# Will this change to a Trainium2 kernel pass its check?

The kernel runs 3 model parts in a row (bitnet, griffin, tinyllama) on the 8 cores of one Trainium2 chip. It is written with Tile and Bass and kept as a source tree under src/, which a build step joins into one file. The check builds it, runs it in the instruction-level simulator with the race detector on, and compares the outputs with a reference. The source before the change passes.

## The change

~~~diff
--- a/src/bitnet/hand_back.py
+++ b/src/bitnet/hand_back.py
@@ -1,6 +1,6 @@
 from src.common.lines import section
 from src.common.tokens import turn_back
-PLAN = {"own": ("work", 0, [64, 5, 256]), "shared": ("work", 2560, [32, 5, 128])}
+PLAN = {"own": ("tail", 8960, [64, 5, 256]), "shared": ("tail", 11520, [32, 5, 128])}
 def landings(f):
     nc = f.nc
     return (nc.dram_tensor("bitnet_own", [8, 64, 5, 256], f.outs[0].dtype, addr_space="Shared"), nc.dram_tensor("bitnet_shared", [8, 32, 5, 128], f.outs[0].dtype, addr_space="Shared"))
--- a/src/common/consts.py
+++ b/src/common/consts.py
@@ -12,6 +12,7 @@
     "eps": ("fix", 2304, [128, 1], F32),
     "one": ("fix", 2336, [128, 1], F32),
     "lnhalf": ("fix", 2368, [128, 1], F32),
+    "zero": ("fix", 6080, [128, 16]),
 }
 EPS = 1e-6
 def make(f):
@@ -30,9 +31,10 @@
             for k in (3, 5, 7):
                 nc.gpsimd.wait_ge(f.pool.sem, n)
                 n = f.pool.up(nc.gpsimd.affine_select(out=c.parity[:, odd, :], in_=c.parity[:, odd, :], pattern=[[0, 128]], compare_op=OP.not_equal, fill=0.0, base=-(k - odd), channel_multiplier=1))
+        f.dve.up(nc.vector.memset(c.zero[:], 0.0))
         f.dve.up(nc.vector.memset(c.eps[:], EPS))
         f.dve.up(nc.vector.memset(c.one[:], 1.0))
         n = f.dve.up(nc.vector.memset(c.lnhalf[:], -0.6931471805599453))
-        s.finish(f.dve, n, c.eps, c.one, c.lnhalf)
+        s.finish(f.dve, n, c.eps, c.one, c.lnhalf, c.zero)
         s.finish(f.pool, f.pool.at, c.ident, c.ones, c.causal, c.ones32, c.parity)
 
--- a/src/common/frame.py
+++ b/src/common/frame.py
@@ -15,5 +15,5 @@
         self.gathers = 0
     def place(self, prefix, table):
         return self.arena.place_all(prefix, table)
-ORDERED = {mybir.EngineType.PE, mybir.EngineType.Activation, mybir.EngineType.DVE, mybir.EngineType.SP}
+ORDERED = {mybir.EngineType.PE, mybir.EngineType.Activation, mybir.EngineType.DVE, mybir.EngineType.Pool}
 
--- /dev/null
+++ b/src/common/warm.py
@@ -0,0 +1,10 @@
+from src.common.lines import section
+def spin(f, s, count, bank):
+    zero, out = f.consts.zero, f.banks[bank]
+    for _ in range(count):
+        inst = f.nc.tensor.matmul(out[:], lhsT=f.consts.ident[:], rhs=zero[:, :1].broadcast_to([128, 512]), start=True, stop=True)
+    s.finish(f.pe, f.pe.up(inst), zero, f.consts.ident, out)
+def wait(f, name, count, bank=7):
+    with section(f, f"warm_{name}") as s:
+        spin(f, s, count, bank)
+
--- a/src/schedule.py
+++ b/src/schedule.py
@@ -2,7 +2,7 @@
 from src.bitnet import loads as bitnet_loads
 from src.bitnet.config import SPEC as BITNET_SPEC
 from src.bitnet.plan import BACK, FRONT, WEIGHTS
-from src.common import consts, vectors
+from src.common import consts, vectors, warm
 from src.common.exchange import gather
 from src.common.frame import ORDERED
 from src.griffin import branches, gates, prepare
@@ -42,6 +42,7 @@
     f.stream.load("bitnet_heads", bitnet_loads.heads(f, w))
     consts.make(f)
     f.ids.read_all()
+    warm.wait(f, "start", 16)
     vectors.turn(f, True)
     lift.run(f, m, w)
     mixed = [t[:] for t in (m.mixG0, m.mixG1, m.mixG2, m.mixG3)]
@@ -63,6 +64,7 @@
         for landing, z in ((b.zG0, b.z0), (b.zG1, b.z1), (b.zG2, b.z2)):
             wire.send(landing[:], z[:], EACH)
         wire.send(b.stats[:], b.row[:1, :], ROW)
+    warm.wait(f, "z", 6)
     low, high = b.remG[:64, 1:9, :], b.remG[64:, 0:8, :]
     with gather(f, [b.hidG0[:], b.hidG1[:], b.hidG2[:], low, high]) as wire:
         gate_up.run(f, b, w, hidden[2:], lower + griffin_loads.gate_r(f, gw))
@@ -71,6 +73,7 @@
         wire.send(low, b.rem[:64, :], EACH)
         wire.send(high, b.rem[:64, :], EACH)
     prepare.run(f, g)
+    warm.wait(f, "hid", 8)
     with gather(f, [g.xG0[:], g.xG1[:], g.stats[:]]) as wire:
         down.run(f, b, w, g, griffin_loads.branches(f, gw) + griffin_loads.gate_i(f, gw))
         wire.send(g.xG0[:], g.z0[:], EACH)
@@ -79,35 +82,40 @@
 def griffin(f, b, g, w, e, t, tw):
     hidden = griffin_loads.hidden(f, w)
     k, v = tiny_loads.past(f, e)
+    warm.wait(f, "x0", 14, bank=6)
     with gather(f, [g.uG0[:], g.uG1[:]]) as wire:
         branches.run(f, g, w, griffin_loads.out(f, w) + hidden[:1])
         wire.send(g.uG0[:], g.u0[:], EACH)
         wire.send(g.uG1[:], g.u1[:], EACH)
-    tiny_prepare.mask(f, e)
     back = f.place("bitnet_back", hand_back.PLAN)
-    own, shared = hand_back.landings(f)
-    with gather(f, [own[:], shared[:]]) as wire:
-        hand_back.turn(f, b, back)
-        wire.send(own[:], back.own[:], WHOLE)
-        wire.send(shared[:], back.shared[:], WHOLE)
+    hand_back.turn(f, b, back)
+    warm.wait(f, "u", 14)
     with gather(f, [g.mG0[:], g.mG1[:]]) as wire:
         gates.run(f, g, w, hidden[1:2] + [k])
         wire.send(g.mG0[:], g.m0[:], EACH)
         wire.send(g.mG1[:], g.m1[:], EACH)
-    hand_back.store(f, own, shared)
+    tiny_prepare.mask(f, e)
+    warm.wait(f, "m", 36)
     with gather(f, [g.zG0[:], g.zG1[:], g.stats[:]]) as wire:
         griffin_mix_out.run(f, g, w, (b.y0, b.y1), hidden[2:])
         wire.send(g.zG0[:], g.zb0[:], EACH)
         wire.send(g.zG1[:], g.zb1[:], EACH)
         wire.send(g.stats[:], g.row[:1, :], ROW)
     tiny_prepare.turn_keys(f, e, (0, 1, 2), (0, 1, 2))
+    own, shared = hand_back.landings(f)
+    with gather(f, [own[:], shared[:]]) as wire:
+        wire.send(own[:], back.own[:], WHOLE)
+        wire.send(shared[:], back.shared[:], WHOLE)
+    warm.wait(f, "z1", 18)
     landings = [x[:] for x in (g.hidG0, g.hidG1, g.hidG2, g.hidG3)]
     with gather(f, landings) as wire:
         griffin_gate_up.run(f, g, w, griffin_loads.down(f, w) + tiny_loads.keys_values(f, tw) + tiny_loads.queries(f, tw))
         for landing, hid in zip(landings, (g.hid0, g.hid1, g.hid2, g.hid3)):
             wire.send(landing, hid[:], EACH)
+    hand_back.store(f, own, shared)
     tiny_prepare.turn_keys(f, e, (3, 4, 5, 6), (1, 2, 3, 5))
     tiny_prepare.rotation(f, t)
+    warm.wait(f, "hid2", 18)
     with gather(f, [t.xG[:], e.stats[:]]) as wire:
         griffin_down.run(f, g, w, e, [v] + tiny_loads.out(f, tw))
         wire.send(t.xG[:], e.z[:], "R p j t -> S p R j t")
@@ -119,6 +127,7 @@
         griffin_back.turn(f, g, back)
         wire.send(own[:], back.own[:], WHOLE)
     tiny_prepare.turn_keys(f, e, (7, 8, 9, 10, 11), (5, 6, 7, 5, 6))
+    warm.wait(f, "x3", 8)
     griffin_back.store(f, own)
 def tinyllama(f, e, t, w):
     t = t.__class__({**vars(t), **vars(e)})
~~~

## Review

The diff moves the hand_back tiles "own" and "shared" from the region "work" to "tail" at 8960 and 11520, and places consts "zero" in "fix" at 6080. Which other tiles of src/ are placed in "tail" or "fix", at which offsets and with which shapes?

~~~text
$ grep -rnE '"(tail|fix)"' src
src/griffin/plan.py:3:    "diag": ("fix", 3200, [128, 2, 4, 128]),
src/griffin/plan.py:5:    "soft": ("fix", 5248, [128, 2], F32),
src/griffin/plan.py:6:    "half_r": ("fix", 5280, [128, 2], F32),
src/griffin/plan.py:7:    "half_i": ("fix", 5312, [128, 2], F32),
src/griffin/plan.py:8:    "bsum": ("fix", 5344, [128, 2], F32),
src/griffin/plan.py:10:    "tmp": ("fix", 5376, [128, 2], F32),
src/griffin/plan.py:24:    "branch": ("tail", 15360, [128, 2, 256], F32),
src/griffin/plan.py:25:    "keep": ("tail", 15360, [128, 2, 256], F32),
src/griffin/plan.py:26:    "rest": ("tail", 17408, [128, 2, 256], F32),
src/griffin/plan.py:27:    "open": ("tail", 19456, [128, 2, 256], F32),
src/griffin/plan.py:39:        PLAN[f"{_n}{_j}"] = ("tail", 15360 + 1024 * (3 * _j + _i), [128, 256], F32)
src/common/arena.py:5:    "fix": 6144,
src/common/arena.py:13:    "tail": 21504,
src/common/consts.py:7:    "ident": ("fix", 0, [128, 128]),
src/common/consts.py:8:    "ones": ("fix", 256, [128, 128]),
src/common/consts.py:9:    "causal": ("fix", 512, [128, 128]),
src/common/consts.py:10:    "ones32": ("fix", 768, [8, 128], F32),
src/common/consts.py:11:    "parity": ("fix", 1280, [8, 2, 128], F32),
src/common/consts.py:12:    "eps": ("fix", 2304, [128, 1], F32),
src/common/consts.py:13:    "one": ("fix", 2336, [128, 1], F32),
src/common/consts.py:14:    "lnhalf": ("fix", 2368, [128, 1], F32),
src/common/vectors.py:5:    "rows": ("fix", 2432, [128, 128]),
src/common/vectors.py:6:    "cols": ("fix", 2688, [128, 40], F32),
src/common/vectors.py:7:    "first_rows": ("fix", 2848, [32, 128]),
src/common/vectors.py:8:    "first_cols": ("fix", 3104, [128, 24], F32),
src/tinyllama/plan.py:3:    "stats": ("fix", 5408, [8, 48], F32),
src/tinyllama/plan.py:4:    "row": ("fix", 5600, [8, 48], F32),
src/tinyllama/plan.py:5:    "z": ("fix", 5792, [128, 2, 48]),
src/tinyllama/plan.py:6:    "mask": ("fix", 5984, [128, 2, 24]),
src/tinyllama/plan.py:10:    "kT": ("tail", 0, [128, 12, 640]),
src/bitnet/plan.py:64:    "wd3": ("tail", 18432, [128, 4, 384]),
src/bitnet/plan.py:70:    WEIGHTS[f"wd{_j}"] = ("tail", 6144 * _j, [128, 8, 384])
~~~

The list shows kT in "tail" from 0, [128, 12, 640], which would cover 8960 and 11520, plus branch, keep, rest, open and wd tiles there; zero at 6080 lies after mask at 5984. How does src/common/arena.py place tiles, and what orders two tiles that share bytes?

~~~text
$ cat -n src/common/arena.py | sed -n '1,60p'
1	from concourse import mybir
2	BF16, F32 = mybir.dt.bfloat16, mybir.dt.float32
3	BYTES = {BF16: 2, F32: 4}
4	SIZES = {
5	    "fix": 6144,
6	    "stem": 28160,
7	    "front": 32768,
8	    "work": 14336,
9	    "wide": 21120,
10	    "side": 16384,
11	    "pair": 16384,
12	    "deep": 34816,
13	    "tail": 21504,
14	    "last": 21184,
15	}
16	def _starts():
17	    out, at = {}, 0
18	    for zone, size in SIZES.items():
19	        out[zone] = at
20	        at += size
21	    return out, at
22	STARTS, TOTAL = _starts()
23	class Arena:
24	    def __init__(self, nc, stack):
25	        self.nc = nc
26	        self.base = (nc.sbuf_base + 31) // 32 * 32
27	        stack.enter_context(nc.sbuf_tensor("arena", [128, TOTAL + 32], mybir.dt.uint8))
28	        self.banks = [nc.alloc_psum_tensor(f"bank{i}", [128, 512], F32) for i in range(8)]
29	    def place(self, name, zone, at, shape, dtype=BF16):
30	        size = BYTES[dtype]
31	        for n in shape[1:]:
32	            size *= n
33	        assert at % 32 == 0 and at + size <= SIZES[zone], f"{name}: {at} + {size} is past the end of {zone}"
34	        return self.nc.alloc_sbuf_tensor_at(name, list(shape), dtype, offset=self.base + STARTS[zone] + at)
35	    def place_all(self, prefix, table):
36	        return Places({name: self.place(f"{prefix}_{name}", *row) for name, row in table.items()})
37	class Places:
38	    def __init__(self, tensors):
39	        self.__dict__.update(tensors)
40	def narrow(bank, cols):
41	    return bank[:, : cols // 2].bitcast(BF16)
~~~

arena.place (lines 29-34) fixes an address by region start plus offset and asserts a 32-byte aligned offset and the region end, so nothing in those lines orders tiles sharing bytes. Following the schedule hunks: in which order do sections stand around hand_back, turn_keys and store, and where is f built and the end written?

~~~text
$ cat -n src/schedule.py | sed -n '18,97p'
18	from src.tinyllama import loads as tiny_loads
19	from src.tinyllama import mix_out as tiny_mix_out
20	from src.tinyllama import prepare as tiny_prepare
21	from src.tinyllama import qkv, residual
22	from src.tinyllama.config import SPEC as TINYLLAMA_SPEC
23	from src.tinyllama.config import TOKENS as LAST
24	from src.tinyllama.plan import EARLY, LATE
25	from src.tinyllama.plan import WEIGHTS as TINYLLAMA_WEIGHTS
26	SPECS = {**BITNET_SPEC, **GRIFFIN_SPEC, **TINYLLAMA_SPEC}
27	EACH = "R p c -> S p R c"
28	ROW = "R p c -> S (R p) c"
29	WHOLE = "R p t c -> S R p t c"
30	def run(f):
31	    m, b, w = f.place("front", FRONT), f.place("back", BACK), f.place("bitnet_w", WEIGHTS)
32	    g, gw = f.place("griffin", GRIFFIN), f.place("griffin_w", GRIFFIN_WEIGHTS)
33	    e, t, tw = f.place("early", EARLY), f.place("late", LATE), f.place("tinyllama_w", TINYLLAMA_WEIGHTS)
34	    f.vectors = f.place("vector", vectors.PLAN)
35	    with f.tc.manual_schedule(engines=ORDERED):
36	        bitnet(f, m, b, w, g, gw)
37	        griffin(f, b, g, gw, e, t, tw)
38	        tinyllama(f, e, t, tw)
39	def bitnet(f, m, b, w, g, gw):
40	    out, hidden, lower = bitnet_loads.out_weights(f, w), bitnet_loads.gate_weights(f, w), bitnet_loads.down_weights(f, w)
41	    f.stream.load("bitnet_tokens", bitnet_loads.tokens(f, m) + [vectors.first_load(f)] + bitnet_loads.tables(f, m), engine=f.nc.scalar)
42	    f.stream.load("bitnet_heads", bitnet_loads.heads(f, w))
43	    consts.make(f)
44	    f.ids.read_all()
45	    vectors.turn(f, True)
46	    lift.run(f, m, w)
47	    mixed = [t[:] for t in (m.mixG0, m.mixG1, m.mixG2, m.mixG3)]
48	    with gather(f, mixed) as wire:
49	        attend.first(f, m, w, bitnet_loads.own_columns(f, m) + out)
50	        rides = ([vectors.rest_load(f)], hidden[:2], [], [])
51	        for i in (1, 2, 3, 4):
52	            if i == 4:
53	                mix_out.early(f, m, w, 0)
54	                mix_out.early(f, m, w, 1)
55	            attend.step(f, m, w, i, rides[i - 1])
56	            wire.send(mixed[i - 1], (m.mix0, m.mix1, m.mix2, m.mix3)[i - 1][:], EACH)
57	    lift.turn_own(f, m)
58	    vectors.turn(f, False)
59	    down.clear_repeats(f, w)
60	    with gather(f, [b.zG0[:], b.zG1[:], b.zG2[:], b.stats[:]]) as wire:
61	        mix_out.early(f, m, w, 2)
62	        mix_out.last(f, m, b, w)
63	        for landing, z in ((b.zG0, b.z0), (b.zG1, b.z1), (b.zG2, b.z2)):
64	            wire.send(landing[:], z[:], EACH)
65	        wire.send(b.stats[:], b.row[:1, :], ROW)
66	    low, high = b.remG[:64, 1:9, :], b.remG[64:, 0:8, :]
67	    with gather(f, [b.hidG0[:], b.hidG1[:], b.hidG2[:], low, high]) as wire:
68	        gate_up.run(f, b, w, hidden[2:], lower + griffin_loads.gate_r(f, gw))
69	        for landing, hid in ((b.hidG0, b.hid0), (b.hidG1, b.hid1), (b.hidG2, b.hid2)):
70	            wire.send(landing[:], hid[:], EACH)
71	        wire.send(low, b.rem[:64, :], EACH)
72	        wire.send(high, b.rem[:64, :], EACH)
73	    prepare.run(f, g)
74	    with gather(f, [g.xG0[:], g.xG1[:], g.stats[:]]) as wire:
75	        down.run(f, b, w, g, griffin_loads.branches(f, gw) + griffin_loads.gate_i(f, gw))
76	        wire.send(g.xG0[:], g.z0[:], EACH)
77	        wire.send(g.xG1[:], g.z1[:], EACH)
78	        wire.send(g.stats[:], g.row[:1, :], ROW)
79	def griffin(f, b, g, w, e, t, tw):
80	    hidden = griffin_loads.hidden(f, w)
81	    k, v = tiny_loads.past(f, e)
82	    with gather(f, [g.uG0[:], g.uG1[:]]) as wire:
83	        branches.run(f, g, w, griffin_loads.out(f, w) + hidden[:1])
84	        wire.send(g.uG0[:], g.u0[:], EACH)
85	        wire.send(g.uG1[:], g.u1[:], EACH)
86	    tiny_prepare.mask(f, e)
87	    back = f.place("bitnet_back", hand_back.PLAN)
88	    own, shared = hand_back.landings(f)
89	    with gather(f, [own[:], shared[:]]) as wire:
90	        hand_back.turn(f, b, back)
91	        wire.send(own[:], back.own[:], WHOLE)
92	        wire.send(shared[:], back.shared[:], WHOLE)
93	    with gather(f, [g.mG0[:], g.mG1[:]]) as wire:
94	        gates.run(f, g, w, hidden[1:2] + [k])
95	        wire.send(g.mG0[:], g.m0[:], EACH)
96	        wire.send(g.mG1[:], g.m1[:], EACH)
97	    hand_back.store(f, own, shared)
~~~

The region placement in src/common/arena.py orders nothing in its printed lines. Which lines of src/common define section, finish, up, the bookkeeping of readers and writers, and the use of ORDERED?

~~~text
$ grep -rnE 'def |class |ORDERED|wait_ge' src/common
src/common/ids.py:1:class Ids:
src/common/ids.py:2:    def __init__(self, nc):
src/common/ids.py:4:    def read_all(self):
src/common/ids.py:7:    def pid(self, engine):
src/common/ids.py:12:    def half(self, engine):
src/common/ids.py:14:    def pair(self, engine):
src/common/tokens.py:2:def turn_back(f, s, chunk, rows, bank, out):
src/common/tokens.py:7:    nc.scalar.wait_ge(f.pe.sem, f.pe.up(inst))
src/common/norm.py:3:def inverse_root(f, out, total, width):
src/common/norm.py:6:        nc.scalar.wait_ge(f.act.sem, f.act.at)
src/common/norm.py:8:    nc.scalar.wait_ge(f.act.sem, at)
src/common/norm.py:10:def squares_row(f, s, groups, row, width, bank, used):
src/common/norm.py:17:            nc.tensor.wait_ge(f.act.sem, counts.pop(0))
src/common/norm.py:20:    nc.scalar.wait_ge(f.pe.sem, n)
src/common/norm.py:24:def spread(f, parts, stats):
src/common/arena.py:16:def _starts():
src/common/arena.py:23:class Arena:
src/common/arena.py:24:    def __init__(self, nc, stack):
src/common/arena.py:29:    def place(self, name, zone, at, shape, dtype=BF16):
src/common/arena.py:35:    def place_all(self, prefix, table):
src/common/arena.py:37:class Places:
src/common/arena.py:38:    def __init__(self, tensors):
src/common/arena.py:40:def narrow(bank, cols):
src/common/lines.py:2:class Line:
src/common/lines.py:3:    def __init__(self, tc, name):
src/common/lines.py:5:    def up(self, inst, by=1):
src/common/lines.py:9:class Section:
src/common/lines.py:10:    def __init__(self):
src/common/lines.py:12:    def finish(self, line, value, *tensors):
src/common/lines.py:15:def section(f, name):
src/common/frame.py:6:class Frame:
src/common/frame.py:7:    def __init__(self, tc, ins, outs, stack):
src/common/frame.py:16:    def place(self, prefix, table):
src/common/frame.py:18:ORDERED = {mybir.EngineType.PE, mybir.EngineType.Activation, mybir.EngineType.DVE, mybir.EngineType.SP}
src/common/stream.py:3:class Stream:
src/common/stream.py:4:    def __init__(self, f):
src/common/stream.py:8:    def issue(self, s, loads, after=None, engine=None):
src/common/stream.py:12:            engine.wait_ge(after[0].sem, after[1])
src/common/stream.py:17:                engine.wait_ge(line.sem, line.at)
src/common/stream.py:23:    def load(self, name, loads, engine=None):
(63 lines in all)
~~~

The schedule (lines 86-97) puts hand_back.turn between mask and gates.run; past keys k are loaded in gates.run, and ORDERED goes to manual_schedule. The list names src/common/lines.py lines 2-15 for Line, Section and section. How do s.finish and section declare dependencies between sections?

~~~text
$ cat -n src/common/lines.py | sed -n '1,40p'
1	from contextlib import contextmanager
2	class Line:
3	    def __init__(self, tc, name):
4	        self.sem, self.at = tc.alloc_semaphore(name), 0
5	    def up(self, inst, by=1):
6	        inst.then_inc(self.sem, by)
7	        self.at += by
8	        return self.at
9	class Section:
10	    def __init__(self):
11	        self.done = {}
12	    def finish(self, line, value, *tensors):
13	        self.done.setdefault((line.sem, value), []).extend(t[:] for t in tensors)
14	@contextmanager
15	def section(f, name):
16	    lines = f.engines + f.stream.ring
17	    for line in lines:
18	        line.at = 0
19	    s = Section()
20	    with f.tc.tile_critical(name=name, done=s.done):
21	        yield s
22	        for line in lines:
23	            if line.at:
24	                s.done.setdefault((line.sem, line.at), [])
~~~

lines.py shows section resets every count at entry and hands done, with the tensors listed by finish, to tile_critical. The diff adds warm.spin writes into bank 7 by default and bank 6 for x0. Which lines of src/ use which PSUM banks, and would an accumulation live across a warm section?

~~~text
$ grep -rnE 'banks|bank\b.*=|bank=|kT\b' src
src/griffin/gates.py:9:        outs = [bank[:, :256] for bank in f.banks[:4]]
src/griffin/gates.py:19:            f.act.up(nc.scalar.activation(out=out[:, j % 2, :], in_=f.banks[j][:, :256], func=ACT.Tanh, bias=half[:, j % 2 : j % 2 + 1], scale=0.5))
src/griffin/gates.py:20:        s.finish(f.act, f.act.at, g.half_r, g.half_i, *f.banks[:4])
src/griffin/down.py:12:        outs = f.banks[0][:, :256], f.banks[4][:, :256]
src/griffin/down.py:24:            s.finish(f.dve, n, f.banks[4 * i], g.x1, y)
src/griffin/down.py:28:        squares_row(f, s, [[(0, t.sq[:, i, :], y[:, TOKENS - NEXT :]) for i, y in enumerate(ys)]], t.row, NEXT, f.banks[5], [t.sq])
src/griffin/mix_out.py:10:        outs = f.banks[4][:, :256], f.banks[5][:, :256]
src/griffin/mix_out.py:20:            s.finish(f.dve, n, f.banks[4 + i], residual[i])
src/griffin/mix_out.py:24:        squares_row(f, s, [[(0, g.sq[:, i, :], g.x1[:, i, :]) for i in (0, 1)]], g.row, 256, f.banks[6], [g.sq])
src/griffin/branches.py:12:        outs = [bank[:, :256] for bank in f.banks[:4]]
src/griffin/branches.py:17:        nc.scalar.wait_ge(f.pe.sem, spread(f, [(f.banks[7][:, :256], c.ones32[:], (0, 256))], g.stats))
src/griffin/branches.py:18:        normed = inverse_root(f, g.rbc[:], f.banks[7][:, :256], WIDTH)
src/griffin/branches.py:20:        s.finish(f.act, normed, f.banks[7], c.eps)
src/griffin/branches.py:29:            n = f.dve.up(nc.vector.tensor_tensor(out=g.branch[:, i, :], in0=f.banks[2 + i][:, :256], in1=g.rbc[:], op=OP.mult))
src/griffin/branches.py:30:            s.finish(f.dve, n, f.banks[2 + i])
src/griffin/branches.py:36:    nc, bank, u = f.nc, f.banks[4 + i], (g.u0, g.u1)[i]
src/griffin/branches.py:38:    n = f.dve.up(nc.vector.tensor_tensor(out=g.p[:, i, 3:259], in0=f.banks[i][:, :256], in1=g.rbc[:], op=OP.mult))
src/griffin/branches.py:39:    s.finish(f.dve, n, f.banks[i])
src/griffin/branches.py:42:        inst = nc.tensor.matmul(bank[:, :256], lhsT=g.diag[:, i, j, :], rhs=g.p[:, i, j : j + 256], start=j == 0, stop=j == 3)
src/griffin/branches.py:46:    n = f.act.up(nc.scalar.activation(out=u[:], in_=bank[:, :256], func=ACT.Identity, bias=g.bsum[:, i : i + 1]))
src/griffin/hand_back.py:9:            turn_back(f, s, y[:], 128, f.banks[1 + i], t.own[:, :, 128 * i : 128 * (i + 1)])
src/griffin/gate_up.py:11:        outs = [bank[:, :256] for bank in f.banks]
src/griffin/gate_up.py:34:    at = f.dve.up(nc.vector.tensor_tensor(out=t[:], in0=f.banks[i][:, :256], in1=g.rbc[:], op=OP.mult))
src/griffin/gate_up.py:37:    at = f.dve.up(nc.vector.tensor_tensor(out=v[:], in0=f.banks[4 + i][:, :256], in1=g.rbc[:], op=OP.mult))
src/griffin/gate_up.py:42:    s.finish(f.dve, at, out, t, gel, v, g.rbc, f.banks[i], f.banks[4 + i])
src/common/tokens.py:4:    view = narrow(bank, 128 * n).rearrange("p (n c) -> p n c", n=n)
src/common/norm.py:18:            inst = nc.tensor.matmul(bank[:1, at : at + sq.shape[1]], lhsT=f.consts.ones[:, :1], rhs=sq, start=i == 0, stop=i == len(group) - 1)
src/common/arena.py:28:        self.banks = [nc.alloc_psum_tensor(f"bank{i}", [128, 512], F32) for i in range(8)]
src/common/frame.py:10:        self.banks = self.arena.banks
src/common/vectors.py:40:    nc, v, bank = f.nc, f.vectors, f.banks[7]
src/tinyllama/mix_out.py:5:    nc, out = f.nc, f.banks[1][:TOKENS, :256]
src/tinyllama/mix_out.py:15:        s.finish(f.dve, f.dve.at, t.y, t.x, f.banks[1])
src/tinyllama/plan.py:10:    "kT": ("tail", 0, [128, 12, 640]),
src/tinyllama/prepare.py:31:def turn_keys(f, t, pairs, banks):
src/tinyllama/prepare.py:34:        for i, (pair, bank) in enumerate(zip(pairs, banks)):
src/tinyllama/prepare.py:37:            view = narrow(f.banks[bank], 640)
src/tinyllama/prepare.py:44:                line, at = f.dve, f.dve.up(nc.vector.tensor_copy(out=t.kT[:, pair, :], in_=view))
src/tinyllama/prepare.py:47:                line, at = f.act, f.act.up(nc.scalar.copy(out=t.kT[:, pair, :], in_=view))
src/tinyllama/prepare.py:48:            freed[bank] = (line.sem, at)
src/tinyllama/prepare.py:49:            s.finish(line, at, t.kT, f.banks[bank])
(103 lines in all)
~~~

turn_keys writes kT per pair (prepare.py lines 44-49); finished banks of griffin and norm never include one held open in the printed lines, though the list cut at 40 of 103. The diff reorders gather around back.own. In src/common/exchange.py, which engine sends, what does gather count, and what marks its reads of back.own done?

~~~text
$ cat -n src/common/exchange.py | sed -n '1,70p'
1	from contextlib import contextmanager
2	GROUP = [list(range(8))]
3	class Wire:
4	    def __init__(self, cc):
5	        self.cc, self.sems = cc, iter(cc.sems)
6	    def send(self, landing, source, pattern):
7	        sem = next(self.sems)
8	        inc = self.cc.remote_dma_broadcast_einops(landing, source, remote_sem=sem, repeat=pattern)
9	        self.cc.wait_inc(sem, inc, acquire=[landing])
10	@contextmanager
11	def gather(f, landings):
12	    f.gathers += 1
13	    with f.tc.collective(replica_groups=GROUP, shared_outs=landings, sems=len(landings), stream=f.gathers % 2) as cc:
14	        yield Wire(cc)
~~~

exchange.py lines 8-14 show sends go through tc.collective on stream f.gathers % 2, with sems and acquire for landings. The frame.py hunk swaps SP for Pool in ORDERED, passed to manual_schedule at schedule.py line 35. Which library lines define manual_schedule, its engines set, and tile_critical's done?

~~~text
$ grep -rnE 'manual_schedule|manual_engines|def tile_critical|def collective' lib/concourse
(library or docs, not printed)
~~~

The search placed manual_schedule at lib/concourse/tile_rust.pyi line 667, collective_wait_slots at 695 and tile_critical at 849. The question left open is what the engine set does: does an engine inside it follow program order, what happens to one left out, and can taking SP out and putting Pool in create a cycle with collective slots?

~~~text
$ cat -n lib/concourse/tile_rust.pyi | sed -n '662,738p'
(library or docs, not printed)
~~~

tile_rust.pyi lines 667-669 give just a signature with an optional engine set and no meaning, so the effect of SP leaving and Pool entering ORDERED stays open. Do the docs say what manual_schedule fixes for the engines in its set, and how tile_critical with done and collective streams order their work?

~~~text
$ grep -rnE 'manual_schedule|tile_critical.*done|done=|stream=|collective.*(slot|order|stream)|program order' docs
(library or docs, not printed)
~~~

02-tile.md lines 147 and 184 say a listed engine issues in written order while data waits are still added, and that done keys finish tiles; slot capacity was not shown. The diff moved back.own out of "work" and its send past gates.run and mix_out. Which griffin tiles lie in "work", and where do those sections write them?

~~~text
$ grep -rnE '"work"|g\.(m0|m1|x1|sq|row|zb0|zb1|h|keep|rest|open)\b|residual|finish\(' src/griffin
src/griffin/gates.py:15:        s.finish(f.pe, f.pe.at, w.wr0, w.wi0, w.wr1, w.wi1, g.uG0, g.uG1)
src/griffin/gates.py:17:            out, half = ((g.keep, g.half_r), (g.open, g.half_i))[j // 2]
src/griffin/gates.py:20:        s.finish(f.act, f.act.at, g.half_r, g.half_i, *f.banks[:4])
src/griffin/gates.py:26:    keep, rest, open_, feed_, trail = (t[:, i, :] for t in (g.keep, g.rest, g.open, g.feed, g.trail))
src/griffin/gates.py:27:    u, m = (g.u0, g.u1)[i], (g.m0, g.m1)[i]
src/griffin/gates.py:47:    s.finish(f.act, n, g.soft, f.consts.lnhalf)
src/griffin/gates.py:48:    s.finish(f.dve, at, u, m, g.keep, g.rest, g.open, g.feed, g.trail, g.side)
src/griffin/down.py:20:        s.finish(f.pe, f.pe.at, *weights, *landed)
src/griffin/down.py:23:            n = f.dve.up(nc.vector.tensor_tensor(out=y[:], in0=outs[i], in1=g.x1[:, i, :], op=OP.add))
src/griffin/down.py:24:            s.finish(f.dve, n, f.banks[4 * i], g.x1, y)
src/griffin/down.py:27:        s.finish(f.act, f.act.at, t.z)
src/griffin/down.py:29:        s.finish(f.act, f.act.at, *ys, f.vectors.cols)
src/griffin/mix_out.py:7:def run(f, g, w, residual, rides):
src/griffin/mix_out.py:16:        s.finish(f.pe, f.pe.at, w.wo0, w.wo1, g.mG0, g.mG1)
src/griffin/mix_out.py:17:        for i, z in enumerate((g.zb0, g.zb1)):
src/griffin/mix_out.py:19:            n = f.dve.up(nc.vector.scalar_tensor_tensor(out=g.x1[:, i, :], in0=outs[i], scalar=col(f, "griffin_b_o", i), in1=residual[i][:, :256], op0=OP.add, op1=OP.add))
src/griffin/mix_out.py:20:            s.finish(f.dve, n, f.banks[4 + i], residual[i])
src/griffin/mix_out.py:22:            n = f.act.up(nc.scalar.activation(out=z[:], in_=g.x1[:, i, :], func=ACT.Copy, scale=col(f, "griffin_g_m", i)))
src/griffin/mix_out.py:23:            s.finish(f.act, n, z)
src/griffin/mix_out.py:24:        squares_row(f, s, [[(0, g.sq[:, i, :], g.x1[:, i, :]) for i in (0, 1)]], g.row, 256, f.banks[6], [g.sq])
src/griffin/mix_out.py:25:        s.finish(f.act, f.act.at, g.x1, f.vectors.cols)
src/griffin/mix_out.py:26:        s.finish(f.dve, f.dve.at, g.x1, f.vectors.cols)
src/griffin/plan.py:11:    "z0": ("work", 4864, [128, 256]),
src/griffin/plan.py:12:    "z1": ("work", 5376, [128, 256]),
src/griffin/plan.py:13:    "sq": ("work", 3840, [128, 2, 256]),
src/griffin/plan.py:14:    "rbc": ("work", 5888, [128, 256], F32),
src/griffin/plan.py:15:    "p": ("work", 6912, [128, 2, 260]),
src/griffin/plan.py:16:    "u0": ("work", 7968, [128, 256]),
src/griffin/plan.py:17:    "u1": ("work", 8480, [128, 256]),
src/griffin/plan.py:18:    "side": ("work", 8992, [128, 2, 256]),
src/griffin/plan.py:19:    "m0": ("work", 0, [128, 256]),
src/griffin/plan.py:20:    "m1": ("work", 512, [128, 256]),
src/griffin/plan.py:21:    "zb0": ("work", 1024, [128, 256]),
src/griffin/plan.py:22:    "zb1": ("work", 1536, [128, 256]),
src/griffin/plan.py:23:    "x1": ("work", 11840, [128, 2, 256], F32),
src/griffin/plan.py:30:    "yy0": ("work", 4864, [128, 256]),
src/griffin/plan.py:31:    "yy1": ("work", 5376, [128, 256]),
src/griffin/plan.py:41:    PLAN[f"hid{_j}"] = ("work", (2048, 2560, 3072, 0)[_j], [128, 256])
src/griffin/branches.py:19:        s.finish(f.pe, f.pe.at, g.stats, c.ones32)
src/griffin/branches.py:20:        s.finish(f.act, normed, f.banks[7], c.eps)
(58 lines in all)
~~~

plan.py lines 19-22 put m0, m1, zb0 and zb1 at "work" 0-2047, which gates.py line 48 and mix_out.py line 23 finish before the moved send, so own could not stay at "work" 0. The search put collective at lib/concourse/tile.py line 2266. Do its slots, streams or source reads make the moved gather block or free back.own early?

~~~text
$ cat -n lib/concourse/tile.py | sed -n '2266,2345p'
(library or docs, not printed)
~~~

collective (tile.py lines 2266-2345) takes ring slots and the barrier semaphores of its replica groups in its stream; those lines did not show the size of the ring or when a source is released, so both stay open. The work overlap is closed by the printed offsets. Does the check on the changed kernel pass, with the "tail" placement holding and Pool in written order not blocking?

## Verdict

1. The change moves the send of back.own and back.shared past gates.run and mix_out, moves both tiles to "tail", adds zero and warm matmuls, and puts Pool for SP in ORDERED.
2. In "work", own (from 0) would meet m0, m1, zb0 and zb1 (plan.py 19-22), finished in gates.py 48 and mix_out.py 23 before the send. "tail" 8960-12799 avoids that.
3. kT covers "tail" 0-15359, with 1280 bytes a pair (640*2). prepare.py 44-47 copies single pairs: 0-2 before the send, and 3-6, ending at 7*1280=8960, after it. Pairs 7-9 (8960-12799) come after the sends. That the send's read holds them back is likely from the data waits of 02-tile.md 184; the release of a send's source was not read.
4. keep and branch begin at 15360, rest at 17408 and open at 19456, all past own and shared. wd1 (6144-12287) lies under own and part of shared, and wd2 (from 12288) under the rest of shared, but down.run precedes hand_back.turn in schedule.py.
5. zero at 6080 follows mask, 5984+96, and ends at 6112, inside 6144.
6. spin lists zero, ident and its bank. griffin's printed banks show none open across a warm; the bitnet and tinyllama bank lists were cut off, so this is open there.
7. Pool in written order meets waits on earlier work, so a cycle is unlikely. Collective slot capacity and SP's freedom remain open. The greatest risk is step 3, likely ordered.

Forecast: passes.

## The check

~~~text
tile_stack_bitnet_griffin_tinyllama.py: 43 modules, 1590 lines
Relative error of output 0 in the simulator: 6.139e-03
Relative error of output 1 in the simulator: 7.781e-03
Relative error of output 2 in the simulator: 7.734e-03
1 passed
~~~

## What the pass rests on

The check passed with relative errors of 6.139e-03, 7.781e-03 and 7.734e-03, so no hazard fired, though a pass does not say why. The printed plan.py lines 19-22 make the "tail" placement the strongest candidate. If both hand_back tiles return to "work" while the send stays late, does the check fail at the send's read?

The placement in "tail" keeps back.own and back.shared intact from hand_back.turn until their later send. With own back at "work" 0-2559 (5*256*2 bytes), gates.run writes m0 and m1 and mix_out writes zb0 and zb1 over 0-2047 before the send reads own. Tile should order these overlapping accesses, likely leaving no race, but the order leaves other tensors' bytes under own. The send should then meet bytes last written through m0, m1, zb0 or zb1.

~~~diff
--- a/src/bitnet/hand_back.py
+++ b/src/bitnet/hand_back.py
@@ -1,6 +1,6 @@
 from src.common.lines import section
 from src.common.tokens import turn_back
-PLAN = {"own": ("tail", 8960, [64, 5, 256]), "shared": ("tail", 11520, [32, 5, 128])}
+PLAN = {"own": ("work", 0, [64, 5, 256]), "shared": ("work", 2560, [32, 5, 128])}
 def landings(f):
     nc = f.nc
     return (nc.dram_tensor("bitnet_own", [8, 64, 5, 256], f.outs[0].dtype, addr_space="Shared"), nc.dram_tensor("bitnet_shared", [8, 32, 5, 128], f.outs[0].dtype, addr_space="Shared"))
~~~

Bad read: the build succeeds, and the simulator stops at the send of bitnet_back_own with a "potentially conflicting with" message naming griffin_m0, griffin_m1, griffin_zb0 or griffin_zb1.

~~~text
tile_stack_bitnet_griffin_tinyllama.py: 43 modules, 1590 lines
E   concourse.bass_interp.WorkerFailure: Worker process crashed during simulation: 1 (exit code 1), 2 (exit code 1), 3 (exit code 1), 4 (exit code 1), 6 (exit code 1), 8 (exit code 1)
E   Worker 1 raised RuntimeError: Attempt to read data for sbuf tensor timed_kernel/bitnet_back_own_1665 (id: 212) accessed memory that's potentially conflicting with
E     - timed_kernel/griffin_m0_200 (debug: Some(OpDebugInfo(OpDebugInfoData { op_name: None, tensorizer_id: None, filename: Some("tile_stack_bitnet_griffin_tinyllama.py"), lineno: Some(37), bass_funcname: Some("common_arena__Arena.place"), kernel_name: Some("test_tile_stack_bitnet_griffin_tinyllama:timed_kernel"), 
E     - timed_kernel/griffin_m1_201 (debug: Some(OpDebugInfo(OpDebugInfoData { op_name: None, tensorizer_id: None, filename: Some("tile_stack_bitnet_griffin_tinyllama.py"), lineno: Some(37), bass_funcname: Some("common_arena__Arena.place"), kernel_name: Some("test_tile_stack_bitnet_griffin_tinyllama:timed_kernel"), 
E     - timed_kernel/griffin_zb0_202 (debug: Some(OpDebugInfo(OpDebugInfoData { op_name: None, tensorizer_id: None, filename: Some("tile_stack_bitnet_griffin_tinyllama.py"), lineno: Some(37), bass_funcname: Some("common_arena__Arena.place"), kernel_name: Some("test_tile_stack_bitnet_griffin_tinyllama:timed_kernel"), 
E     - timed_kernel/griffin_zb1_203 (debug: Some(OpDebugInfo(OpDebugInfoData { op_name: None, tensorizer_id: None, filename: Some("tile_stack_bitnet_griffin_tinyllama.py"), lineno: Some(37), bass_funcname: Some("common_arena__Arena.place"), kernel_name: Some("test_tile_stack_bitnet_griffin_tinyllama:timed_kernel"), 
E    [len(self.mem_ids) = 214]
E   caused by RuntimeError: in instruction I-2013: OpDebugInfo(OpDebugInfoData { op_name: None, tensorizer_id: None, filename: Some("tile_stack_bitnet_griffin_tinyllama.py"), lineno: Some(223), bass_funcname: Some("common_exchange__Wire.send"), kernel_name: Some("test_tile_stack_bitnet_griffin_tinyllama:timed_kernel"), 
E   (The other workers' errors are in this exception's `raised`, and on stderr.)
1 failed
~~~

## Why

In src/schedule.py the changed kernel fills back.own in hand_back.turn but sends it after gates.run and griffin_mix_out.run, which write m0, m1, zb0 and zb1 at "work" 0-2047. The change puts own at "tail" 8960-11519, away from those four tiles, and it passed. With own and shared returned to "work" and the late send kept, Wire.send's read of bitnet_back_own failed as potentially conflicting with those four tensors. The runs do not isolate shared's move, the order of the send and turn_keys' later copies into kT pairs 7-9 on the same "tail" bytes, the warm matmuls, or Pool replacing SP in ORDERED. In these runs, the kernel held where own's bytes were not rewritten through another tile between hand_back.turn and the send, and failed where they were.

Read before the verdict: src/common/arena.py:1-60, src/schedule.py:18-97, src/common/lines.py:1-40, src/common/exchange.py:1-70, lib/concourse/tile_rust.pyi:662-738, lib/concourse/tile.py:2266-2345.
